# Will this change to a Trainium2 kernel pass its check?

The kernel runs 3 model parts in a row (starcoder3, gmlpb, pe) on the 8 cores of one Trainium2 chip. It is written with Tile and Bass and kept as a source tree under src/, which a build step joins into one file. The check builds it, runs it in the instruction-level simulator with the race detector on, and compares the outputs with a reference. The source before the change passes.

## The change

~~~diff
--- a/src/common/arena.py
+++ b/src/common/arena.py
@@ -7,7 +7,7 @@
     "turned": (2, 3),
     "mixed": 4,
     "beside": (5, 6, 7),
-    "first_norm": (0, 1, 2, 3),
+    "first_norm": (0, 1, 2, 3, 4),
     "queries": (0, 1, 2, 3, 4, 5),
     "rotation": (6, 7),
     "turn_a": (1, 2, 3),
--- a/src/common/attention.py
+++ b/src/common/attention.py
@@ -8,6 +8,7 @@
     def __init__(self, k, scores, weights, turned, banks, small):
         self.k, self.scores, self.weights, self.turned, self.banks, self.small = k, scores, weights, turned, banks, small
         self.count, self.out_credit, self.last = 0, {}, {}
+        self.outs = set()
     def begin(self, tile):
         k, width, keys = self.k, 128 * tile.n, tile.keys()
         scores = k.bank(self.scores.take(k.PE))[:, 0:width]
@@ -47,6 +48,7 @@
     def product(self, tile):
         k, pT = self.k, self.pT(tile)
         k.PE.wait(tile.ready, self.out_credit.get(tile.bank))
+        self.outs.add(tile.bank)
         for j in range(tile.n):
             last = k.pe.matmul(tile.out(), tile.value(j), pT[:, j, :], start=j == 0, stop=j == tile.n - 1)
         tile.done = k.PE.mark(last)
--- a/src/common/flip.py
+++ b/src/common/flip.py
@@ -13,10 +13,10 @@
     if on_act:
         return k.ACT.mark(k.act.activation(out, in_, ACT.Identity, bias=bias, scale=gain))
     return k.DVE.mark(k.dve.tensor_scalar(out, in_, gain, bias, OP.mult, OP.add))
-def turn_rows(k, own, n, blocks, ready, gain, bias, banks, on_act=False):
-    rows, bank = n.shape[0], banks.take(k.PE)
+def turn_rows(k, own, block, blocks, ready, gain, bias, banks, on_act=False):
+    rows, bank = own.shape[-1], banks.take(k.PE)
     k.PE.wait(ready)
-    view, turned = flip(k, bank, [n[:, b, :] for b in blocks], k.mem["ident"][:], rows)
+    view, turned = flip(k, bank, [block(b) for b in blocks], k.mem["ident"][:], rows)
     (k.ACT if on_act else k.DVE).wait(turned)
     for i, b in enumerate(blocks):
         point = affine_copy(k, on_act, own[:, i, :], view[:, i, :], gain(b), bias(b))
--- a/src/common/norm_rows.py
+++ b/src/common/norm_rows.py
@@ -1,11 +1,13 @@
 from src.common.kern import OP
 EPS = 1e-5
-def row_stats(k, x, stats, mv, ready=None, eps=EPS):
-    dve, (rows, width) = k.DVE, x.shape
-    n = width // 512
-    for i in range(n):
+def row_stats(k, pieces, stats, mv, ready=None, eps=EPS):
+    dve, n = k.DVE, len(pieces)
+    for i, piece in enumerate(pieces):
+        x = piece()
+        rows = x.shape[0]
         dve.wait(ready[i] if ready else None)
-        dve.mark(k.dve.bn_stats(stats[:rows, i, :], x[:, 512 * i : 512 * i + 512]))
+        last = k.dve.bn_stats(stats[:rows, i, :], x)
+    dve.mark(last)
     dve.wait_own()
     dve.mark(k.dve.bn_aggr(mv[:rows, :], stats[:rows, 0:n, :]))
     dve.wait_own()
@@ -14,14 +16,8 @@
     rows, cols = variance.shape
     k.POOL.wait(k.DVE.mark(k.dve.tensor_scalar(variance, variance, eps, None, OP.add)))
     return k.POOL.mark(k.pool.tensor_tensor(variance, variance, k.mem["minus_half"][:rows, :cols], OP.pow))
-def center_scale(k, out, x, mv, ready, pieces=1):
+def center_scale(k, out, x, mv, ready=None):
     k.DVE.wait(ready)
-    rows, width = x.shape
-    n = width // pieces
-    points = []
-    for i in range(pieces):
-        cols = slice(n * i, n * i + n)
-        args = mv[:rows, 0:1], mv[:rows, 1:2], OP.subtract, OP.mult
-        points.append(k.DVE.mark(k.dve.tensor_scalar(out[:, cols], x[:, cols], *args)))
-    return points
+    rows = x.shape[0]
+    return k.DVE.mark(k.dve.tensor_scalar(out, x, mv[:rows, 0:1], mv[:rows, 1:2], OP.subtract, OP.mult))
 
--- a/src/common/rows.py
+++ b/src/common/rows.py
@@ -1,10 +1,7 @@
 from concourse import bass
 P, OWN = 128, 16
-def own_rows(k, out, dram, tiles):
-    pairs = []
-    for n, t in enumerate(tiles):
-        pairs.append((out[OWN * n : OWN * n + OWN, :], dram[bass.ds(k.pid * OWN + P * t, OWN), :]))
-    return pairs
+def own_rows(k, dram, cols):
+    return dram.rearrange("(t q) f -> t q f", q=P)[:, bass.ds(k.pid * OWN, OWN), cols]
 def natural(by_core, first, n):
     cols = by_core[:, :, OWN * first : OWN * (first + n)]
     return cols.rearrange("q c (t p) -> q t c p", p=OWN)
--- a/src/common/setup.py
+++ b/src/common/setup.py
@@ -12,7 +12,8 @@
         at(f"vec{page}", [128, 128], F32, offset + 512 * page, ("start", "end"))
     at("small", [128, 64], F32, offset + 1024, ("start", "end"))
     at("minus_half", [128, 8], F32, offset + 1280, ("start", "end"))
-    return offset + 1312
+    at("scratch", [128, 8], F32, offset + 1312, ("start", "end"))
+    return offset + 1344
 def matrices(k):
     m = k.mem
     with section(k, "identity"):
@@ -37,6 +38,9 @@
         cols = k.vec.columns(name)
         point = k.ACT.mark(k.act.mul(cols, cols, factor))
     k.over(point, bank, f"vec{page}")
+def table(k, function):
+    with section(k, f"table_{function}"):
+        k.ACT.mark(k.act.activation(k.mem["scratch"][:, 0:1], k.mem["minus_half"][:, 0:1], function))
 def warm(k, n, name, bank=7):
     with section(k, f"warm_{name}"):
         for i in range(n):
--- a/src/common/weave.py
+++ b/src/common/weave.py
@@ -29,7 +29,6 @@
             next(it)
         att.over()
         banks.over(k)
-        for bank, point in att.out_credit.items():
-            k.over(point, bank)
-        k.over([(line, line.count, k.section_id) for line in (k.PE, k.ACT) if line.count], mix)
+        ends = [(line, line.count, k.section_id) for line in (k.PE, k.ACT) if line.count]
+        k.over(ends, mix, *(bank for bank in att.outs if bank in k.touched))
 
--- a/src/gmlpb/rows.py
+++ b/src/gmlpb/rows.py
@@ -7,15 +7,15 @@
 def stats(k, b, x):
     with section(k, f"gm_rowstats{b}"):
         small = k.mem["small"]
-        row_stats(k, x(), small[0:ROWS, 0:6].rearrange("p (n s) -> p n s", s=6), small[0:ROWS, 48:50])
+        row_stats(k, [x], small[0:ROWS, 0:6].rearrange("p (n s) -> p n s", s=6), small[0:ROWS, 48:50])
 def turn(k, b, x):
     m = k.mem
     with section(k, f"gm_turn{b}"):
         turns = Ring([0])
-        (ready,) = center_scale(k, m["gm_rows_n"][:], x(), m["small"][0:ROWS, 48:50], None)
+        ready = center_scale(k, m["gm_rows_n"][:], x(), m["small"][0:ROWS, 48:50])
         gain, bias = (lambda i: k.vec(f"gm_g_a{b}", i)), (lambda i: k.vec(f"gm_b_a{b}", i))
-        n = m["gm_rows_n"][:].rearrange("r (k p) -> r k p", p=128)
-        k.over(turn_rows(k, m["gm_h_own"], n, range(KT), ready, gain, bias, turns), "gm_h_own")
+        block = lambda i: m["gm_rows_n"][:, 128 * i : 128 * i + 128]
+        k.over(turn_rows(k, m["gm_h_own"], block, range(KT), ready, gain, bias, turns), "gm_h_own")
         turns.over(k)
 def add_bias(k, b, x):
     with section(k, f"gm_bias{b}"):
--- a/src/pe/enter.py
+++ b/src/pe/enter.py
@@ -6,17 +6,17 @@
     with section(k, "pe_stats"):
         small = k.mem["small"]
         stats_ = small[:, 0:6].rearrange("p (n s) -> p n s", s=6)
-        row_stats(k, k.mem["gm_y"][0:ROWS, :], stats_, small[:, 48:50])
+        row_stats(k, [lambda: k.mem["gm_y"][0:ROWS, :]], stats_, small[:, 48:50])
 def norm(k):
     m = k.mem
     with section(k, "pe_in"):
-        (ready,) = center_scale(k, m["pe_n"][:], m["gm_y"][0:ROWS, :], m["small"][:, 48:50], None)
+        ready = center_scale(k, m["pe_n"][:], m["gm_y"][0:ROWS, :], m["small"][:, 48:50])
         points, gain, bias = [], (lambda i: k.vec("pe_g_a", i)), (lambda i: k.vec("pe_b_a", i))
-        n, banks = m["pe_n"][:].rearrange("r (k p) -> r k p", p=P), Ring([0, 1])
+        block, banks = (lambda i: m["pe_n"][:, P * i : P * i + P]), Ring([0, 1])
         for half in range(2):
             own = m["pe_h_own"][:, 4 * half : 4 * half + 4, :]
             shifted = [(lambda i, f=f: f(4 * half + i)) for f in (gain, bias)]
-            points.append(turn_rows(k, own, n, range(4), ready, *shifted, banks, on_act=half == 1))
+            points.append(turn_rows(k, own, block, range(4), ready, *shifted, banks, on_act=half == 1))
         banks.over(k)
         k.over(points, "pe_h_own")
 def tables(k):
--- a/src/pe/layer.py
+++ b/src/pe/layer.py
@@ -1,15 +1,17 @@
 from src.common.exchange import meeting
+from src.common.kern import ACT
 from src.common.order import Ring, section
 from src.common.parts import Parts
 from src.common.root import LastOutput, Output
+from src.common.setup import table
 from src.gmlpb import rows
 from src.pe import attend, enter, loads, mlp, owned, qkv
 from src.pe.config import COLS, TILES
 def early_loads(k):
     k.stream.send([loads.tables(k), loads.w_qkv(k), loads.weights(k, "o")])
 def late_loads(k):
+    k.stream.send([loads.repeated(k, "pe_scales", ("ls_a", "ls_m")), loads.repeated(k, "pe_bias", ("b_o", "b_down"))])
     k.stream.send([loads.weights(k, "up"), loads.weights(k, "down")])
-    k.stream.send([loads.repeated(k, "pe_scales", ("ls_a", "ls_m")), loads.repeated(k, "pe_bias", ("b_o", "b_down"))])
 def send_parts(k, meet):
     for t in range(TILES):
         meet.scatter_rows(k.mem[f"pe_recv{t}"][:], k.mem[f"pe_part{t}"][:])
@@ -30,6 +32,7 @@
     k.rest.fill("pe_h")
     late_loads(k)
     qkv.run(k)
+    table(k, ACT.Exp)
     k.rest.fill("pe_qkv")
     recv = [m[f"pe_recv{t}"][:] for t in range(TILES)]
     high = [k.rest.output(range(2)), k.rest.output(range(2, 5))]
@@ -46,6 +49,7 @@
             owned.norm(k, ready, turns)
             sums.over(k)
             turns.over(k)
+        table(k, ACT.Gelu_apprx_tanh)
         meet.gather_turned(m["pe_h2"][:], m["pe_h2_own"])
         owned.base(k, 1, lambda cols: m["pe_x4"][:, cols])
         k.rest.fill("pe_h2")
--- a/src/pe/owned.py
+++ b/src/pe/owned.py
@@ -26,13 +26,15 @@
 def norm(k, ready, turns):
     m, small = k.mem, k.mem["small"]
     mv, last = small[:, 50:52], {}
-    rstd = row_stats(k, m["pe_x4"][:], small[:, 12:24].rearrange("p (n s) -> p n s", s=6), mv, ready)
-    scaled = center_scale(k, m["pe_n2"][:], m["pe_x4"][:], mv, rstd, pieces=2)
+    half = [lambda name, i=i: m[name][:, 512 * i : 512 * i + 512] for i in range(2)]
+    pieces = [lambda i=i: half[i]("pe_x4") for i in range(2)]
+    rstd = row_stats(k, pieces, small[:, 12:24].rearrange("p (n s) -> p n s", s=6), mv, ready)
+    scaled = [center_scale(k, half[i]("pe_n2"), half[i]("pe_x4"), mv, rstd) for i in range(2)]
     gain, bias = (lambda b: k.vec("pe_g_m", b)), (lambda b: k.vec("pe_b_m", b))
     for g in range(2):
         own, blocks = m["pe_h2_own"][:, 4 * g : 4 * g + 4, :], range(4 * g, 4 * g + 4)
-        n = m["pe_n2"][:].rearrange("r (k p) -> r k p", p=128)
-        point = turn_rows(k, own, n, blocks, scaled[g], gain, bias, turns, on_act=g == 1)
+        block = lambda b: m["pe_n2"][:, 128 * b : 128 * b + 128]
+        point = turn_rows(k, own, block, blocks, scaled[g], gain, bias, turns, on_act=g == 1)
         last[point[0]] = point
     k.over(list(last.values()), "pe_h2_own")
     assert KT == 8
--- a/src/starcoder3/config.py
+++ b/src/starcoder3/config.py
@@ -5,7 +5,10 @@
 KT = WIDTH // P
 TILES, WINDOW_TILES = 5, 4
 UP_BLOCKS = HIDDEN // CORES // P
-GROUPS = (5, 5, 7, 7)
+PIECE = 6
+PIECES = KT // PIECE
+GROUPS = (5, 5, 5, 5, 4)
+LAST = len(GROUPS) - 1
 HALF = KT // 2
 COLS = WIDTH // 512
 ROWS = 16 * TILES
@@ -18,6 +21,10 @@
         self.at = slice(first, first + n)
 A, B = Chunk("A", 0, 2), Chunk("B", 2, 3)
 CHUNKS = (A, B)
+def piece(rows, g):
+    return rows[:, P * PIECE * g : P * PIECE * (g + 1)]
+def block(rows, b):
+    return piece(rows, b // PIECE).rearrange("r (p j) -> r j p", j=PIECE)[:, b % PIECE, :]
 def group_of(groups):
     return [(g, i) for g, n in enumerate(groups) for i in range(n)]
 
--- a/src/starcoder3/layer.py
+++ b/src/starcoder3/layer.py
@@ -2,7 +2,8 @@
 from src.common.exchange import meeting
 from src.common.order import Ring, section
 from src.common.parts import Parts
-from src.common.setup import warm
+from src.common.kern import ACT
+from src.common.setup import table, warm
 from src.gmlpb import layer as gm_layer
 from src.gmlpb import loads as gm_loads
 from src.gmlpb import positions as gm_positions
@@ -10,9 +11,9 @@
 from src.gmlpb.config import OWN as GM_OWN
 from src.pe import loads as pe_loads
 from src.starcoder3 import attend, down, kv, ln1, loads, q, residual, up
-from src.starcoder3.config import A, B, COLS, TILES, UP_BLOCKS
+from src.starcoder3.config import A, B, COLS, LAST, TILES, UP_BLOCKS
 def first_loads(k):
-    k.stream.send([loads.rows(k)])
+    k.stream.send(loads.rows(k))
     k.side_stream.send([loads.affine(k), loads.vectors(k), loads.rotation(k), loads.bias_kv(k)])
     k.stream.send([load for g in range(4) for load in loads.w_kv(k, g)])
     k.stream.send([loads.w_q(k, g) for g in range(4)], max_dma_last_dim=768)
@@ -22,8 +23,9 @@
     k.stream.send([(name, dmas)] + gm_loads.biases(k))
 def queries(k):
     m = k.mem
-    with meeting(k, [m[f"sc_h{g}"][:] for g in range(4)] + [m["sc_k_raw"][:], m["sc_v"][:]]) as meet:
-        warm(k, 34, "start")
+    with meeting(k, [m[f"sc_h{g}"][:] for g in range(LAST + 1)] + [m["sc_k_raw"][:], m["sc_v"][:]]) as meet:
+        table(k, ACT.Exp)
+        warm(k, 28, "start")
         ln1.affine(k)
         ln1.run(k)
         ln1.send(k, meet)
@@ -31,7 +33,7 @@
         kv.send(k, meet)
         ln1.vectors(k)
         ln1.tables(k)
-    k.stream.hold(["sc_h3"])
+    k.stream.hold([f"sc_h{LAST}"])
     k.stream.send(loads.residual(k))
     k.stream.send([loads.w_o(k, h) for h in range(3)] + [loads.w_up(k, g) for g in range(4)])
     other_vectors(k)
@@ -80,6 +82,7 @@
     for b in range(2):
         gm_positions.permute(k, b)
 def sum_b(k):
+    table(k, ACT.Gelu_apprx_tanh)
     with section(k, "sc_sumB"):
         sums = Ring(BANKS["sums_b"])
         for j in range(COLS):
--- a/src/starcoder3/ln1.py
+++ b/src/starcoder3/ln1.py
@@ -1,33 +1,41 @@
 from src.common.arena import BANKS
-from src.common.flip import turn_rows
+from src.common.flip import flip, turn_rows
 from src.common.norm_rows import center_scale, row_stats
 from src.common.order import Ring, section
 from src.common.setup import turn_vectors
-from src.starcoder3.config import GROUPS, KT, P, SCALE, TILES, TOKENS
+from src.starcoder3.config import GROUPS, P, PIECE, PIECES, SCALE, TILES, TOKENS, block, piece
 def run(k):
     m = k.mem
     with section(k, "sc_stats"):
         small = m["small"]
         stats, mv = small[:, 0:36].rearrange("p (n s) -> p n s", s=6), small[:, 48:50]
-        row_stats(k, m["sc_x"][:], stats, mv)
+        row_stats(k, [lambda i=i: m[f"sc_x_{i // 3}"][:, 512 * (i % 3) : 512 * (i % 3) + 512] for i in range(6)], stats, mv)
     with section(k, "sc_ln1"):
-        n, banks, first = m["sc_n"], Ring(BANKS["first_norm"]), 0
-        scaled = center_scale(k, n[:], m["sc_x"][:], m["small"][:, 48:50], None, pieces=2)
+        n, banks, first, scaled = m["sc_n"], Ring(BANKS["first_norm"]), 0, []
+        gain, bias = (lambda b: k.affine("g_a", b)), (lambda b: k.affine("b_a", b))
         for g, blocks in enumerate(GROUPS):
-            gain, bias = (lambda b: k.affine("g_a", b)), (lambda b: k.affine("b_a", b))
-            own, view = m[f"sc_h_own{g}"], n[:].rearrange("r (p k) -> r k p", k=KT)
-            point = turn_rows(k, own, view, range(first, first + blocks), scaled, gain, bias, banks, on_act=g in (1, 3))
+            tiles = range(first, first + blocks)
+            while len(scaled) < min(PIECES, -(-tiles.stop // PIECE) + (g == 0)):
+                i = len(scaled)
+                x = piece(m[f"sc_x_{i // 2}"][:], i % 2)
+                scaled.append(center_scale(k, piece(n[:], i), x, m["small"][:, 48:50]))
+            own, ready = m[f"sc_h_own{g}"], scaled[(tiles.stop - 1) // PIECE]
+            point = turn_rows(k, own, lambda b: block(n[:], b), tiles, ready, gain, bias, banks, on_act=g in (1, 3))
             k.over(point, f"sc_h_own{g}")
             first += blocks
         banks.over(k)
 def affine(k):
     with section(k, "sc_affine"):
-        k.POOL.mark(k.pool.tensor_copy(k.mem["sc_affine"][:], k.mem["sc_affine_raw"][:]))
+        raw = k.mem["sc_affine_raw"][:].rearrange("r (p j) -> r j p", j=PIECE)
+        view, turned = flip(k, 5, [raw[:, j, :] for j in range(PIECE)], k.mem["ident"][:], 4 * PIECES)
+        out = k.mem["sc_affine"][:].rearrange("p i (g j) -> p i g j", j=PIECE)
+        k.ACT.wait(turned)
+        k.ACT.mark(k.act.copy(out, view.rearrange("p j (i g) -> p i g j", g=PIECES)))
 def vectors(k):
     with section(k, "sc_vectors"):
         turn_vectors(k, 0, 4, scaled=[("sc_b_q", SCALE)])
 def send(k, meet):
-    for g in range(4):
+    for g in range(len(GROUPS)):
         meet.gather_turned(k.mem[f"sc_h{g}"][:], k.mem[f"sc_h_own{g}"])
 def tables(k):
     m = k.mem
--- a/src/starcoder3/loads.py
+++ b/src/starcoder3/loads.py
@@ -1,18 +1,20 @@
 from src.common.rows import own_rows
-from src.starcoder3.config import A, B, P, TILES
-def tiles(dram):
-    return dram.rearrange("(p k) f -> p k f", p=P)
+from src.starcoder3.config import A, B, P, PIECE, PIECES, TILES, WIDTH
+def piece(dram, g):
+    return dram[P * PIECE * g : P * PIECE * (g + 1), :].rearrange("(p j) f -> p j f", p=P)
 def whole(k, name, source):
     return name, [(k.mem[name][:], source)]
 def rows(k):
-    return "sc_x", own_rows(k, k.mem["sc_x"], k.ins["starcoder3_x"], range(TILES))
+    half, x = WIDTH // 2, k.ins["starcoder3_x"]
+    return [(f"sc_x_{i}", [(k.mem[f"sc_x_{i}"][:], own_rows(k, x, slice(half * i, half * i + half)))]) for i in range(2)]
 def vectors(k):
     names = ("b_q", "b_up")
     return k.vec.loads(0, [("sc_" + name, "starcoder3_" + name) for name in names])
 def affine(k):
     out, pairs = k.mem["sc_affine_raw"], []
     for i, name in enumerate(("g_a", "b_a", "g_m", "b_m")):
-        pairs.append((out[:, i, :], k.ins["starcoder3_" + name].rearrange("(p k) -> p k", p=P)))
+        row = k.ins["starcoder3_" + name].rearrange("(g c) -> g c", g=PIECES)
+        pairs.append((out[PIECES * i : PIECES * (i + 1), :], row))
     return "sc_affine_raw", pairs
 def rotation(k):
     out = k.mem["sc_rot_raw"]
@@ -21,19 +23,20 @@
     out = k.mem["sc_bias_kv"]
     return "sc_bias_kv", [(out[:, 256 * i : 256 * i + 256], k.ins["starcoder3_" + n][:].unsqueeze(0)) for i, n in enumerate(("b_k", "b_v"))]
 def w_kv(k, g):
-    return [whole(k, f"sc_w{n}{g}", tiles(k.ins["starcoder3_w_" + n])[:, 6 * g : 6 * g + 6, :]) for n in "kv"]
+    return [whole(k, f"sc_w{n}{g}", piece(k.ins["starcoder3_w_" + n], g)) for n in "kv"]
 def w_q(k, g):
-    return whole(k, f"sc_wq{g}", tiles(k.ins["starcoder3_w_q"])[:, 6 * g : 6 * g + 6, :])
+    return whole(k, f"sc_wq{g}", piece(k.ins["starcoder3_w_q"], g))
 def w_up(k, g):
-    return whole(k, f"sc_wup{g}", tiles(k.ins["starcoder3_w_up"])[:, 6 * g : 6 * g + 6, :])
+    return whole(k, f"sc_wup{g}", piece(k.ins["starcoder3_w_up"], g))
 def w_o(k, h):
     return whole(k, f"sc_wo{h}", k.ins["starcoder3_w_o"][P * h : P * h + P, :])
 def w_down(k, b):
     return whole(k, f"sc_wdown{b}", k.ins["starcoder3_w_down"][P * b : P * b + P, :])
 def residual(k):
-    x, out = k.mem["sc_x"], []
+    out, half = [], WIDTH // 2
     for c in (A, B):
-        name, rows_ = f"sc_x1{c.name}", x[16 * c.first : 16 * c.first + c.rows, :]
-        out.append((name, [(k.mem[name][:], rows_)], "sc_x"))
+        name, rows_ = f"sc_x1{c.name}", slice(16 * c.first, 16 * c.first + c.rows)
+        pairs = [(k.mem[name][:, half * i : half * i + half], k.mem[f"sc_x_{i}"][rows_, :]) for i in range(2)]
+        out.append((name, pairs, "sc_x_0", "sc_x_1"))
     return out
 
--- a/src/starcoder3/plan.py
+++ b/src/starcoder3/plan.py
@@ -1,5 +1,5 @@
 from src.common.kern import BF16, F32
-from src.starcoder3.config import A, B, CHUNKS, COLS, GROUPS, HALF, HEADS, KT, ROWS, TILES, TOKENS, UP_BLOCKS, WIDTH
+from src.starcoder3.config import A, B, CHUNKS, COLS, GROUPS, HALF, HEADS, KT, P, PIECE, PIECES, ROWS, TILES, TOKENS, UP_BLOCKS, WIDTH
 SLOT = 6144
 RA, RB, RC, RD, RE, RF, S = 0, 31232, 61952, 92672, 129536, 147968, 166400
 def place(k, s):
@@ -31,7 +31,7 @@
         at(f"sc_high_recv{t}", [128, 512 * (COLS - 1)], BF16, RD + 5120 * t, ("gm_0", "end"))
     at("sc_affine", [128, 4, KT], F32, places["end"] + 2560, ("start", "sc_upA"))
     at("vec_rows1", [128, 128], BF16, places["end"] + 2944, ("start", "sc_upA"))
-    at("sc_affine_raw", [128, 4, KT], BF16, RC + 4 * SLOT + 1280, ("start", "sc_ln1"))
+    at("sc_affine_raw", [4 * PIECES, P * PIECE], BF16, RC + 4 * SLOT + 1280, ("start", "sc_ln1"))
     at("sc_y0", [ROWS, 512], BF16, places["end"], ("gm_0", "end"))
     return places
 def weights(at):
@@ -39,20 +39,21 @@
         at(f"sc_wk{g}", [128, 6, 256], BF16, RB + SLOT * g, ("start", "sc_kv"))
         at(f"sc_wv{g}", [128, 6, 256], BF16, RB + SLOT * g + 3072, ("start", "sc_kv"))
         at(f"sc_wq{g}", [128, 6, 384], BF16, RE + 4608 * g, ("start", "sc_q"))
-        at(f"sc_wup{g}", [128, 6, 768], BF16, RD + 9216 * g, ("start", "sc_upB"))
+        at(f"sc_wup{g}", [128, 6, 768], BF16, RD + 9216 * g, ("sc_att" if g == 3 else "start", "sc_upB"))
     for h in range(HEADS):
         at(f"sc_wo{h}", [128, WIDTH], BF16, RF + SLOT * h, ("start", "sc_collectA"))
     for b in range(UP_BLOCKS):
         base, first = (RE, "sc_att") if b < 3 else (RF, "sc_upA")
         at(f"sc_wdown{b}", [128, WIDTH], BF16, base + SLOT * (b % 3), (first, "gm_1"))
 def first_norm(at):
-    at("sc_x", [ROWS, WIDTH], BF16, RC, ("start", "sc_ln1"))
+    at("sc_x_0", [ROWS, WIDTH // 2], BF16, RC, ("start", "sc_ln1"))
+    at("sc_x_1", [ROWS, WIDTH // 2], BF16, RB + 4 * SLOT, ("start", "sc_ln1"))
     at("sc_n", [ROWS, WIDTH], BF16, RC + SLOT, ("start", "sc_ln1"))
-    own, all_ = RC + 2 * SLOT, RA
+    own, slots = RC + 2 * SLOT, (RA, RA + 6400, RA + 12800, RA + 22016, RD + 27648)
     for g, n in enumerate(GROUPS):
         at(f"sc_h_own{g}", [128, n, ROWS], BF16, own, ("start", "sc_kv"))
-        at(f"sc_h{g}", [128, 8, n, ROWS], BF16, all_ + 256 * (g == 3), ("start", "sc_q"))
-        own, all_ = own + 160 * n, all_ + 1280 * n
+        at(f"sc_h{g}", [128, 8, n, ROWS], BF16, slots[g], ("start", "sc_q"))
+        own += 160 * n
     at("sc_k_rows", [ROWS, 256], BF16, RC + 2 * SLOT + 3840, ("start", "sc_kv"))
     at("sc_k_dup", [128, 8, ROWS], BF16, RC + 2 * SLOT + 4352, ("start", "sc_kv"))
     at("sc_v_dup", [ROWS, 8, 128], BF16, RC + 3 * SLOT, ("start", "sc_kv"))
--- a/src/starcoder3/q.py
+++ b/src/starcoder3/q.py
@@ -2,7 +2,7 @@
 from src.common.order import Ring, section
 from src.common.rope import Rotation
 from src.common.rows import by_tile, natural
-from src.starcoder3.config import CHUNKS, GROUPS, HEADS, KT, P, SCALE
+from src.starcoder3.config import CHUNKS, GROUPS, HEADS, KT, LAST, P, SCALE
 def group(k, pair, g):
     m, (head, c, bank) = k.mem, pair
     out, first = by_tile(k.bank(bank)[:, 0 : c.size]), sum(GROUPS[:g])
@@ -16,7 +16,7 @@
     m = k.mem
     with section(k, "sc_q"):
         pairs = [(head, c, BANKS["queries"][2 * head + i]) for head in range(HEADS) for i, c in enumerate(CHUNKS)]
-        for g in range(3):
+        for g in range(LAST):
             for pair in pairs:
                 group(k, pair, g)
         raws, banks = Ring([f"sc_raw{i}" for i in range(3)]), Ring(BANKS["rotation"])
@@ -28,7 +28,7 @@
         for pair in pairs + [None]:
             if pair:
                 head, c, bank = pair
-                ready, psum = group(k, pair, 3), k.bank(bank)[:, 0 : c.size]
+                ready, psum = group(k, pair, LAST), k.bank(bank)[:, 0 : c.size]
             if begun:
                 (h, b), (raw, at, point) = begun
                 raws.at = at
--- a/src/starcoder3/residual.py
+++ b/src/starcoder3/residual.py
@@ -3,7 +3,7 @@
 from src.common.kern import OP
 from src.common.norm_rows import center_scale, inverse_root
 from src.common.order import Ring, section
-from src.starcoder3.config import HALF, KT, WIDTH
+from src.starcoder3.config import HALF, PIECE, WIDTH, block, piece
 def add_bias(k, chunk, name):
     x1, row = k.mem[f"sc_x1{chunk.name}"], k.ins["starcoder3_" + name][:].unsqueeze(0)
     k.pool.dma_start(out=x1[:], in_=row.to_broadcast([chunk.rows, WIDTH]), accum_op=OP.add, max_dma_last_dim=3072)
@@ -21,22 +21,21 @@
         k.DVE.mark(k.dve.bn_aggr(mv[:rows, :], k.mem["small"][:rows, 16:52].rearrange("p (n s) -> p n s", s=6)))
         k.DVE.wait_own()
         inverse_root(k, mv[:rows, 1:2])
-def scale(k, chunk):
+def scale(k, chunk, half):
     x1, n, mv = k.mem[f"sc_x1{chunk.name}"], k.mem[f"sc_n2{chunk.name}"], k.mem["small"][:, 52:54]
-    return center_scale(k, n[:], x1[:], mv, None, pieces=3)
+    return [center_scale(k, piece(n[:], g), piece(x1[:], g), mv) for g in (2 * half, 2 * half + 1)]
 def turn(k, chunk, half, ready, banks):
     own, n, points = k.mem[f"sc_h2{chunk.name}_own{half}"], k.mem[f"sc_n2{chunk.name}"], []
     gain, bias = (lambda b: k.affine("g_m", b)), (lambda b: k.affine("b_m", b))
     for i in range(2):
-        blocks = range(HALF * half + 6 * i, HALF * half + 6 * i + 6)
-        piece, view = own[:, 6 * i : 6 * i + 6, :], n[:].rearrange("r (p k) -> r k p", k=KT)
-        points.append(turn_rows(k, piece, view, blocks, ready, gain, bias, banks, i == 1))
+        blocks, out = range(HALF * half + PIECE * i, HALF * half + PIECE * (i + 1)), own[:, PIECE * i : PIECE * (i + 1), :]
+        points.append(turn_rows(k, out, lambda b: block(n[:], b), blocks, ready[i], gain, bias, banks, on_act=i == 0))
     k.over(points, f"sc_h2{chunk.name}_own{half}")
 def turn_and_send(k, chunk, meet, free, pieces=lambda half: None):
     name, banks = chunk.name, Ring(free)
     for half in range(2):
         with section(k, f"sc_turn{name}{half}"):
-            scaled = scale(k, chunk) if half == 0 else None
+            scaled = scale(k, chunk, half)
             pieces(half)
             turn(k, chunk, half, scaled, banks)
             banks.over(k)
~~~

## Review

The diff places sc_h4 at RD + 27648, which equals RD + 9216 * 3, the address of sc_wup3, and moves the start of sc_wup3 to sc_att. The hunk in src/starcoder3/layer.py changes the hold before the w_up loads. In which order does this file hold and send the loads around sc_q and sc_att?

~~~text
$ cat -n src/starcoder3/layer.py | sed -n '1,75p'
1	from src.common.arena import BANKS
2	from src.common.exchange import meeting
3	from src.common.order import Ring, section
4	from src.common.parts import Parts
5	from src.common.setup import warm
6	from src.gmlpb import layer as gm_layer
7	from src.gmlpb import loads as gm_loads
8	from src.gmlpb import positions as gm_positions
9	from src.gmlpb.config import BLOCKS as GM_BLOCKS
10	from src.gmlpb.config import OWN as GM_OWN
11	from src.pe import loads as pe_loads
12	from src.starcoder3 import attend, down, kv, ln1, loads, q, residual, up
13	from src.starcoder3.config import A, B, COLS, TILES, UP_BLOCKS
14	def first_loads(k):
15	    k.stream.send([loads.rows(k)])
16	    k.side_stream.send([loads.affine(k), loads.vectors(k), loads.rotation(k), loads.bias_kv(k)])
17	    k.stream.send([load for g in range(4) for load in loads.w_kv(k, g)])
18	    k.stream.send([loads.w_q(k, g) for g in range(4)], max_dma_last_dim=768)
19	def other_vectors(k):
20	    name, dmas = k.vec.loads(1, gm_loads.vectors(k) + pe_loads.vectors(k))
21	    dmas += k.vec.own_loads(1, gm_loads.own_vectors(k), GM_BLOCKS, GM_OWN)
22	    k.stream.send([(name, dmas)] + gm_loads.biases(k))
23	def queries(k):
24	    m = k.mem
25	    with meeting(k, [m[f"sc_h{g}"][:] for g in range(4)] + [m["sc_k_raw"][:], m["sc_v"][:]]) as meet:
26	        warm(k, 34, "start")
27	        ln1.affine(k)
28	        ln1.run(k)
29	        ln1.send(k, meet)
30	        kv.run(k)
31	        kv.send(k, meet)
32	        ln1.vectors(k)
33	        ln1.tables(k)
34	    k.stream.hold(["sc_h3"])
35	    k.stream.send(loads.residual(k))
36	    k.stream.send([loads.w_o(k, h) for h in range(3)] + [loads.w_up(k, g) for g in range(4)])
37	    other_vectors(k)
38	    for c in (A, B):
39	        residual.add_bias(k, c, "b_o")
40	    q.run(k)
41	def attention(k):
42	    m, woven = k.mem, attend.Woven(k)
43	    outs = [m[f"sc_recv{t}"][:] for t in range(TILES)] + [m[f"sc_h2{c.name}{half}"][:] for c in (A, B) for half in range(2)]
44	    with meeting(k, outs) as meet:
45	        woven.run("sc_att0", 11)
46	        attend.send(k, meet, [0, 1])
47	        def sum_piece(mixed, j):
48	            residual.collect_piece(k, A, j, woven.banks)
49	        woven.run("sc_att1", 2)
50	        woven.extra = [lambda mixed, j=j: sum_piece(mixed, j) for j in range(COLS)]
51	        woven.parts.evacuate_by(("act",))
52	        woven.run("sc_att2", 1)
53	        attend.send(k, meet, [2])
54	        k.stream.hold(["sc_recv2"])
55	        k.stream.send([loads.w_down(k, b) for b in range(3)])
56	        woven.run("sc_att3", 2)
57	        residual.norm(k, A)
58	        woven.run("sc_att4", 1)
59	        parts = Parts(k, Ring(BANKS["rest"]), ("act",))
60	        def last_pieces(half):
61	            attend.project(k, parts, TILES - 1, half)
62	            parts.banks.over(k)
63	        residual.turn_and_send(k, A, meet, BANKS["turn_a"], last_pieces)
64	        with section(k, "sc_att5"):
65	            for j in range(2, COLS):
66	                attend.project(k, parts, TILES - 1, j)
67	            parts.banks.over(k)
68	        attend.send(k, meet, range(3, TILES))
69	        residual.add_bias(k, A, "b_down")
70	        gm_layer.vectors(k)
71	        up.blocks(k, A, 0)
72	        sum_b(k)
73	        up.blocks(k, A, 1, range(3))
74	        residual.turn_and_send(k, B, meet, BANKS["turn_b"])
75	        up.blocks(k, A, 1, range(3, UP_BLOCKS))
~~~

Lines 34 to 40 hold the stream on sc_h3, send residual, w_o, w_up 0 to 3 and the other vectors, and only then run q; w_up 3 would thus stand ahead of other_vectors in program order. How does k.stream hold and send, and what does each transfer wait for? The likely home of the stream class is src/common/stream.py, named after k.stream at line 34.

~~~text
$ cat -n src/common/stream.py | sed -n '1,60p'
1	class Stream:
2	    def __init__(self, k, name, engine, depth):
3	        self.k, self.name, self.engine, self.turn = k, name, engine, 0
4	        self.held = k.tc.alloc_semaphore(f"{name}_held")
5	        self.ring = [k.tc.alloc_semaphore(f"{name}{i}") for i in range(depth)]
6	    def hold(self, names):
7	        done = {}
8	        with self.k.tc.tile_critical(name=f"{self.name}_hold{self.turn}", done=done):
9	            tensors = [self.k.mem[x][:] for x in names]
10	            self.engine.keepalive_nop([self.engine.lower_ap(x) for x in tensors])
11	            self.engine.nop().then_inc(self.held, 1)
12	            done[(self.held, 1)] = tensors
13	    def send(self, loads, **how):
14	        assert len(loads) <= len(self.ring)
15	        done = {}
16	        with self.k.tc.tile_critical(name=f"{self.name}_{self.turn}", done=done):
17	            for name, dmas, *sources in loads:
18	                sem = self.ring[self.turn % len(self.ring)]
19	                self.turn += 1
20	                for out, in_ in dmas:
21	                    self.engine.dma_start(out=out, in_=in_, **how).then_inc(sem, 16)
22	                done[(sem, 16 * len(dmas))] = [self.k.mem[x][:] for x in (name, *sources)]
~~~

Lines 14 to 22 issue each transfer inside one tile_critical per send, on ring semaphores by turn, with no wait written there. Hazards so far: sc_wup3 over sc_h4, a critical that blocks before q, the ring shifted by one turn now that sc_x comes in two loads, arrivals of sc_h4. Where does src/ define the memory behind k.mem and touched, and build the streams?

~~~text
$ grep -rnE 'Stream\(|self\.mem\b|class |touched|def over|def at\(|lifetime|alloc_semaphore|def place\(|sections?\.index|"sc_att|sc_wup|sc_h\{|sc_x\b' src
src/starcoder3/config.py:12:class Chunk:
src/starcoder3/layer.py:25:    with meeting(k, [m[f"sc_h{g}"][:] for g in range(4)] + [m["sc_k_raw"][:], m["sc_v"][:]]) as meet:
src/starcoder3/layer.py:45:        woven.run("sc_att0", 11)
src/starcoder3/layer.py:49:        woven.run("sc_att1", 2)
src/starcoder3/layer.py:52:        woven.run("sc_att2", 1)
src/starcoder3/layer.py:56:        woven.run("sc_att3", 2)
src/starcoder3/layer.py:58:        woven.run("sc_att4", 1)
src/starcoder3/layer.py:64:        with section(k, "sc_att5"):
src/starcoder3/q.py:12:        moving = natural(m[f"sc_h{g}"][:, :, i, :], c.first, c.n)
src/starcoder3/plan.py:5:def place(k, s):
src/starcoder3/plan.py:26:        at(f"sc_part{t}", [128, WIDTH], BF16, RB + SLOT * t, ("sc_att", "sc_att" if t < 2 else "sc_collectA"))
src/starcoder3/plan.py:27:        at(f"sc_recv{t}", [128, WIDTH], BF16, RC + SLOT * t, ("sc_att", "sc_collectA"))
src/starcoder3/plan.py:42:        at(f"sc_wup{g}", [128, 6, 768], BF16, RD + 9216 * g, ("start", "sc_upB"))
src/starcoder3/plan.py:46:        base, first = (RE, "sc_att") if b < 3 else (RF, "sc_upA")
src/starcoder3/plan.py:49:    at("sc_x", [ROWS, WIDTH], BF16, RC, ("start", "sc_ln1"))
src/starcoder3/plan.py:54:        at(f"sc_h{g}", [128, 8, n, ROWS], BF16, all_ + 256 * (g == 3), ("start", "sc_q"))
src/starcoder3/plan.py:64:    at("sc_q", [128, HEADS, TOKENS], BF16, s, ("sc_q", "sc_att"))
src/starcoder3/plan.py:65:    at("sc_kT", [128, TOKENS], BF16, s + 3840, ("sc_q", "sc_att"))
src/starcoder3/plan.py:66:    at("sc_v", [128, TILES, 128], BF16, s + 5120, ("sc_kv", "sc_att"))
src/starcoder3/plan.py:68:        at(f"sc_p{i}", [128, 512], BF16, s + 6400 + 1024 * i, ("sc_att", "sc_att"))
src/starcoder3/plan.py:69:        at(f"sc_pT{i}", [128, 512], BF16, s + 9472 + 1024 * i, ("sc_att", "sc_att"))
src/starcoder3/plan.py:73:    at("sc_mix", [128, HEADS, TOKENS], BF16, places["mix"], ("sc_att", "sc_collectA"))
src/starcoder3/rest.py:8:class Rest:
src/starcoder3/up.py:11:        w = m[f"sc_wup{kt // 6}"][:, kt % 6, P * b : P * b + P]
src/starcoder3/loads.py:8:    return "sc_x", own_rows(k, k.mem["sc_x"], k.ins["starcoder3_x"], range(TILES))
src/starcoder3/loads.py:28:    return whole(k, f"sc_wup{g}", tiles(k.ins["starcoder3_w_up"])[:, 6 * g : 6 * g + 6, :])
src/starcoder3/loads.py:34:    x, out = k.mem["sc_x"], []
src/starcoder3/loads.py:37:        out.append((name, [(k.mem[name][:], rows_)], "sc_x"))
src/starcoder3/attend.py:26:class Woven:
src/starcoder3/ln1.py:12:        row_stats(k, m["sc_x"][:], stats, mv)
src/starcoder3/ln1.py:15:        scaled = center_scale(k, n[:], m["sc_x"][:], m["small"][:, 48:50], None, pieces=2)
src/starcoder3/ln1.py:31:        meet.gather_turned(k.mem[f"sc_h{g}"][:], k.mem[f"sc_h_own{g}"])
src/pe/plan.py:4:def place(k, places):
src/schedule.py:15:    k.stream, k.side_stream = Stream(k, "sp", k.sp, 12), Stream(k, "act", k.act, 5)
src/common/parts.py:1:class Parts:
src/common/kern.py:9:class Kern:
src/common/kern.py:15:        self.section_id, self.touched, self.listed = 0, None, None
src/common/kern.py:16:        self.mem = Arena(nc, self.touch)
src/common/kern.py:22:        if self.touched is not None:
src/common/kern.py:23:            self.touched[name] = tensor
(68 lines in all)
~~~

The listing shows k.mem is an Arena at src/common/kern.py line 16 and the sp stream has depth 12 at src/schedule.py line 15; the section order did not show. The Arena lies likely in src/common/arena.py, which the diff also edits. How does it place, free and share overlapping tensors, and which banks do first_norm and its neighbours hold?

~~~text
$ cat -n src/common/arena.py | sed -n '1,75p'
1	import math
2	from concourse import mybir
3	from src.stages import WHEN
4	SLAB = 207 * 1024
5	BANKS = {
6	    "scores": (0, 1),
7	    "turned": (2, 3),
8	    "mixed": 4,
9	    "beside": (5, 6, 7),
10	    "first_norm": (0, 1, 2, 3),
11	    "queries": (0, 1, 2, 3, 4, 5),
12	    "rotation": (6, 7),
13	    "turn_a": (1, 2, 3),
14	    "hidden": (0, 1, 2, 3, 4, 5),
15	    "sums_b": (6, 7),
16	    "turn_b": (0, 1, 6, 7),
17	    "low": (4, 5, 6),
18	    "rest": (6, 7),
19	}
20	class Placed:
21	    def __init__(self, name, handle, touch):
22	        self.name, self.handle, self.touch, self.shape = name, handle, touch, handle.shape
23	    def __getitem__(self, key):
24	        self.touch(self.name, self.handle)
25	        return self.handle[key]
26	class Arena:
27	    def __init__(self, nc, touch):
28	        self.nc, self.touch = nc, touch
29	        self.base = -(-nc.sbuf_base // 32) * 32
30	        nc.alloc_sbuf_tensor("arena", [128, SLAB], mybir.dt.uint8)
31	        self.placed, self.tensors = [], {}
32	    def place(self, name, shape, dtype, offset, life):
33	        size, life = math.prod(shape[1:]) * mybir.dt.size(dtype), (WHEN[life[0]], WHEN[life[1]])
34	        assert offset % 32 == 0 and offset + size <= SLAB, (name, offset, size)
35	        for other, at, length, lives in self.placed:
36	            apart = at + length <= offset or offset + size <= at or lives[1] < life[0] or life[1] < lives[0]
37	            assert apart, f"{name} {offset, size, life} meets {other} {at, length, lives}"
38	        self.placed.append((name, offset, size, life))
39	        handle = self.nc.alloc_sbuf_tensor_at(name, list(shape), dtype, offset=self.base + offset)
40	        self.tensors[name] = Placed(name, handle, self.touch)
41	    def __getitem__(self, name):
42	        return self.tensors[name]
~~~

The earlier listing placed Kern, with touched, section_id and the Arena, in src/common/kern.py from line 9. The diff changes marks in row_stats and the over call of weave, which lean on it. What do over and touch do with the tensors touched in a section?

~~~text
$ cat -n src/common/kern.py | sed -n '1,75p'
1	from concourse import mybir
2	from src.common.arena import Arena
3	from src.common.order import Line
4	BF16, F32 = mybir.dt.bfloat16, mybir.dt.float32
5	OP, ACT = mybir.AluOpType, mybir.ActivationFunctionType
6	AX = mybir.AxisListType
7	CORES = 8
8	EVERYONE = [list(range(CORES))]
9	class Kern:
10	    def __init__(self, tc, ins, outs):
11	        self.tc, self.nc, self.ins, self.outs = tc, tc.nc, ins, outs
12	        nc = tc.nc
13	        self.pe, self.act, self.dve, self.pool, self.sp = nc.tensor, nc.scalar, nc.vector, nc.gpsimd, nc.sync
14	        self.pid = nc.sync.partition_id()
15	        self.section_id, self.touched, self.listed = 0, None, None
16	        self.mem = Arena(nc, self.touch)
17	        self.banks = [nc.alloc_psum_tensor(f"bank{i}", [128, 512], F32) for i in range(8)]
18	        engines = (("pe", nc.tensor), ("act", nc.scalar), ("dve", nc.vector), ("pool", nc.gpsimd))
19	        self.lines = [Line(self, engine, name + "_line") for name, engine in engines]
20	        self.PE, self.ACT, self.DVE, self.POOL = self.lines
21	    def touch(self, name, tensor):
22	        if self.touched is not None:
23	            self.touched[name] = tensor
24	    def over(self, points, *names):
25	        points = points if isinstance(points, list) else [points]
26	        if all(point[2] == self.section_id for point in points):
27	            for name in names:
28	                self.listed[name] = points
29	    def affine(self, name, tile):
30	        i = ("g_a", "b_a", "g_m", "b_m").index(name)
31	        return self.mem["sc_affine"][:, i, tile : tile + 1]
32	    def bank(self, i):
33	        self.touch(i, self.banks[i])
34	        return self.banks[i][:]
35	    def bank16(self, i):
36	        return self.bank(i).bitcast(BF16)
~~~

Arena asserts alignment, the slab size and that two tensors are apart in bytes or in stage life, and checks no access order; Kern lists touched tensors, while Line and section sit in src/common/order.py by the import. Line 36 of src/starcoder3/layer.py still sends w_up 3 before q.run at line 40. What does a section declare to Tile for touched tensors, and how do mark, wait and over order reads?

~~~text
$ cat -n src/common/order.py | sed -n '1,80p'
1	from contextlib import contextmanager
2	class Line:
3	    def __init__(self, k, engine, name):
4	        self.k, self.engine, self.count = k, engine, 0
5	        self.sem = k.tc.alloc_semaphore(name)
6	    def mark(self, instruction):
7	        instruction.then_inc(self.sem, 1)
8	        self.count += 1
9	        return self, self.count, self.k.section_id
10	    def wait(self, *points):
11	        for point in points:
12	            if isinstance(point, list):
13	                self.wait(*point)
14	            elif point and point[2] == self.k.section_id:
15	                self.engine.wait_ge(point[0].sem, point[1])
16	    def wait_own(self):
17	        self.engine.wait_ge(self.sem, self.count)
18	class Ring:
19	    def __init__(self, buffers):
20	        self.buffers, self.credit, self.turn, self.at = list(buffers), [None] * len(buffers), 0, 0
21	    def take(self, writer):
22	        self.at = self.turn % len(self.buffers)
23	        self.turn += 1
24	        writer.wait(self.credit[self.at])
25	        return self.buffers[self.at]
26	    def free(self, points, at=None):
27	        self.credit[self.at if at is None else at] = points
28	    def over(self, k):
29	        for name, points in zip(self.buffers, self.credit):
30	            if points:
31	                k.over(points, name)
32	@contextmanager
33	def section(k, name):
34	    k.section_id += 1
35	    for line in k.lines:
36	        line.count = 0
37	    k.touched, k.listed, done = {}, {}, {}
38	    with k.tc.tile_critical(name=name, done=done):
39	        yield
40	        for name, tensor in k.touched.items():
41	            points = k.listed.get(name) or [(line, line.count) for line in k.lines if line.count]
42	            for point in points:
43	                done.setdefault((point[0].sem, point[1]), []).append(tensor[:])
44	        for line in k.lines:
45	            if line.count:
46	                done.setdefault((line.sem, line.count), [])
47	    k.touched = k.listed = None
~~~

How does Tile order criticals over tensors whose addresses overlap?

~~~text
$ grep -rnE 'tile_critical|overlap|keepalive_nop|alloc_sbuf_tensor_at' docs
(library or docs, not printed)
~~~

The search pointed to docs/trainium-docs/programming-models/02-tile.md lines 118 to 160; line 154 there counts tensors that alloc_sbuf_tensor_at placed on shared bytes under different names (own SBTensorHandles excepted) as aliases, ordered at the edges of sections with done=. Which order does Tile keep between an early alias write and a later read?

~~~text
$ cat -n docs/trainium-docs/programming-models/02-tile.md | sed -n '114,172p'
(library or docs, not printed)
~~~

By page lines 153 and 154, at the edges of sections with done=, such aliases are ordered as overlapping accesses to one tensor would be, so a later sc_q read would wait for the earlier w_up 3 load instead of preceding it. Which operand does q.py read for the last group, and what does that section wait for before it?

~~~text
$ cat -n src/starcoder3/q.py | sed -n '1,50p'
1	from src.common.arena import BANKS
2	from src.common.order import Ring, section
3	from src.common.rope import Rotation
4	from src.common.rows import by_tile, natural
5	from src.starcoder3.config import CHUNKS, GROUPS, HEADS, KT, P, SCALE
6	def group(k, pair, g):
7	    m, (head, c, bank) = k.mem, pair
8	    out, first = by_tile(k.bank(bank)[:, 0 : c.size]), sum(GROUPS[:g])
9	    for i in range(GROUPS[g]):
10	        kt = first + i
11	        w = m[f"sc_wq{kt // 6}"][:, kt % 6, P * head : P * head + P]
12	        moving = natural(m[f"sc_h{g}"][:, :, i, :], c.first, c.n)
13	        product = k.pe.matmul(out, w, moving, start=kt == 0, stop=kt == KT - 1)
14	    return k.PE.mark(product)
15	def run(k):
16	    m = k.mem
17	    with section(k, "sc_q"):
18	        pairs = [(head, c, BANKS["queries"][2 * head + i]) for head in range(HEADS) for i, c in enumerate(CHUNKS)]
19	        for g in range(3):
20	            for pair in pairs:
21	                group(k, pair, g)
22	        raws, banks = Ring([f"sc_raw{i}" for i in range(3)]), Ring(BANKS["rotation"])
23	        rotation = Rotation(k, "half_turn", raws, [f"sc_turn{i}" for i in range(4)], banks)
24	        for c in CHUNKS:
25	            raw, cols = natural(m["sc_k_raw"][:], c.first, c.n), c.cols
26	            rotation.finish(m["sc_kT"][:, cols], raw, None, m["sc_cos"][:, cols], m["sc_sin"][:, cols], by_tile)
27	        begun = None
28	        for pair in pairs + [None]:
29	            if pair:
30	                head, c, bank = pair
31	                ready, psum = group(k, pair, 3), k.bank(bank)[:, 0 : c.size]
32	            if begun:
33	                (h, b), (raw, at, point) = begun
34	                raws.at = at
35	                out = m["sc_q"][:, h, b.cols]
36	                rotation.finish(out, raw, point, m["sc_cos"][:, b.cols], m["sc_sin"][:, b.cols])
37	            if pair:
38	                raw, point = rotation.start(psum, ready, k.vec("sc_b_q", head), SCALE)
39	                begun = (head, c), (raw, raws.at, point)
40	                k.over(point, bank)
41	        banks.over(k)
~~~

Line 12 of src/starcoder3/q.py reads sc_h of each group, and lines 17 to 31 hold no wait that precedes the w_up 3 load; with LAST = 4 line 31 reads sc_h4 after that load in program order. Does the library detect a read of bytes whose last writer used another overlapping tensor, and what does it report?

~~~text
$ grep -rnE 'stale|uninitiali[sz]ed (read|memory)|[Rr]ead of (unwritten|uninit)|overlap.?kill|another tensor|different tensor|overwritten by|was killed|no longer live' lib/concourse
(library or docs, not printed)
~~~

That search over lib/concourse showed no line about a checked read of reused bytes, so detection is not shown. Does the simulator or its race detector, under src's alloc_sbuf_tensor_at placement, track which tensor wrote each byte, perhaps under words such as owner, poison or unwritten?

~~~text
$ grep -rnE 'unwritten|never written|[Uu]ninit|poison|bytes? (it|that) (does|do) not own|last writer|owner of (the )?bytes|reads? .*(released|reused|freed) |InvalidRead|BadRead|detect_uninit' lib/concourse/bass_interp.py
(library or docs, not printed)
~~~

Line 1258 of lib/concourse/bass_interp.py names poison at allocation; no line printed there shows ownership of reused bytes. That leaves open how a read of sc_h4 after the w_up 3 load is reported. Do the library lines name a check that a read tensor was the last writer of its bytes?

~~~text
$ grep -rnE '([Rr]ead|[Aa]ccess)[a-z]* .{0,80}(invalidat|overwritten|clobbered|not been written|not written|undefined|no writer|without a write|before (it is|being|any) writ|aliasing|replaced by)' lib/concourse
(library or docs, not printed)
~~~

The last search showed no ownership check in lib/concourse, so its reporting stays unread. The deciding order is read: src/starcoder3/layer.py lines 34 to 40 load sc_wup3 before q.run, and src/starcoder3/q.py line 12 reads sc_h4 there. Still open are the shifted semaphore ring, the sc_x_1 slot, the new bank 4 and the marks in row_stats. What does the check report for this kernel?

## Verdict

1. The change makes five groups and puts sc_h4 at RD + 27648, the bytes of sc_wup3 (RD + 9216 * 3). The plan moves the life of sc_wup3 to sc_att, but src/starcoder3/layer.py line 36 still sends w_up 3 before q.run at line 40.
2. Before, sc_wup3 lay at the same RD + 27648 but the sc_h tiles lay in RA, so that early load touched no bytes of the rows that q reads.
3. Now line 34 holds the stream only until sc_h4 has arrived. Stream.send (src/common/stream.py lines 13 to 22) adds no wait for sc_q. Arena.place (src/common/arena.py lines 35 to 37) compares declared lives, not the moment of the load.
4. By docs/trainium-docs/programming-models/02-tile.md lines 153 and 154, at the edges of sections with done=, Tile orders accesses to tensors that alloc_sbuf_tensor_at placed on shared bytes under different names (own SBTensorHandles excepted) as it would overlapping accesses to one tensor. The load therefore waits for earlier accesses of sc_h4, and sc_q, later in program order, waits for the load. No race or cycle follows from this order.
5. src/starcoder3/q.py lines 12 and 31, with LAST = 4, then read sc_h4. Its 8 * 4 * 80 * 2 = 5120 bytes lie inside the 9216 bytes of sc_wup3, so they hold weights. This weighs most and likely fires as a bad read; if the simulator does not notice, likely wrong values.
6. Open and weighed lower: the shifted semaphore ring, the sc_x_1 slot, bank 4, and the single mark in row_stats.

Forecast: bad read.

## The check

~~~text
tile_stack_starcoder3_gmlpb_pe.py: 50 modules, 1833 lines
E   concourse.bass_interp.WorkerFailure: Worker process crashed during simulation: 1 (exit code 1), 2 (exit code 1), 3 (exit code 1), 4 (exit code 1), 5 (exit code 1), 6 (exit code 1), 7 (exit code 1), 8 (exit code 1)
E   Worker 1 raised RuntimeError: Attempt to read data for sbuf tensor timed_kernel/sc_h4_146 (id: 57) accessed memory that's potentially conflicting with
E     - timed_kernel/sc_wup3_124 (debug: Some(OpDebugInfo(OpDebugInfoData { op_name: None, tensorizer_id: None, filename: Some("tile_stack_starcoder3_gmlpb_pe.py"), lineno: Some(46), bass_funcname: Some("common_arena__Arena.place"), kernel_name: Some("test_tile_stack_starcoder3_gmlpb_pe:timed_kernel"), 
E    [len(self.mem_ids) = 233]
E   caused by RuntimeError: in instruction I-889: OpDebugInfo(OpDebugInfoData { op_name: None, tensorizer_id: None, filename: Some("tile_stack_starcoder3_gmlpb_pe.py"), lineno: Some(1568), bass_funcname: Some("starcoder3_q__group"), kernel_name: Some("test_tile_stack_starcoder3_gmlpb_pe:timed_kernel"), 
E   (The other workers' errors are in this exception's `raised`, and on stderr.)
1 failed
~~~

## Finding the cause

The output names sc_h4 read in q group with sc_wup3 as the conflicting writer, as the order of lines 36 and 40 implied. A later send of w_up 3 would make the sp engine wait for sc_q. Which other code uses the sp engine or its stream, and where are the tiles of the last group read?

~~~text
$ grep -rnE 'k\.sp\b|nc\.sync|(^|[^_])stream\.(send|hold)|sc_h\{|sc_wup|loads\.w_up|other_vectors' src
src/starcoder3/layer.py:16:    k.stream.send(loads.rows(k))
src/starcoder3/layer.py:18:    k.stream.send([load for g in range(4) for load in loads.w_kv(k, g)])
src/starcoder3/layer.py:19:    k.stream.send([loads.w_q(k, g) for g in range(4)], max_dma_last_dim=768)
src/starcoder3/layer.py:20:def other_vectors(k):
src/starcoder3/layer.py:23:    k.stream.send([(name, dmas)] + gm_loads.biases(k))
src/starcoder3/layer.py:26:    with meeting(k, [m[f"sc_h{g}"][:] for g in range(LAST + 1)] + [m["sc_k_raw"][:], m["sc_v"][:]]) as meet:
src/starcoder3/layer.py:36:    k.stream.hold([f"sc_h{LAST}"])
src/starcoder3/layer.py:37:    k.stream.send(loads.residual(k))
src/starcoder3/layer.py:38:    k.stream.send([loads.w_o(k, h) for h in range(3)] + [loads.w_up(k, g) for g in range(4)])
src/starcoder3/layer.py:39:    other_vectors(k)
src/starcoder3/layer.py:56:        k.stream.hold(["sc_recv2"])
src/starcoder3/layer.py:57:        k.stream.send([loads.w_down(k, b) for b in range(3)])
src/starcoder3/layer.py:79:    k.stream.hold(["sc_recv4"])
src/starcoder3/layer.py:80:    k.stream.send([loads.w_down(k, b) for b in range(3, UP_BLOCKS)])
src/starcoder3/q.py:12:        moving = natural(m[f"sc_h{g}"][:, :, i, :], c.first, c.n)
src/starcoder3/plan.py:42:        at(f"sc_wup{g}", [128, 6, 768], BF16, RD + 9216 * g, ("sc_att" if g == 3 else "start", "sc_upB"))
src/starcoder3/plan.py:55:        at(f"sc_h{g}", [128, 8, n, ROWS], BF16, slots[g], ("start", "sc_q"))
src/starcoder3/up.py:11:        w = m[f"sc_wup{kt // 6}"][:, kt % 6, P * b : P * b + P]
src/starcoder3/loads.py:30:    return whole(k, f"sc_wup{g}", piece(k.ins["starcoder3_w_up"], g))
src/starcoder3/ln1.py:39:        meet.gather_turned(k.mem[f"sc_h{g}"][:], k.mem[f"sc_h_own{g}"])
src/pe/layer.py:11:    k.stream.send([loads.tables(k), loads.w_qkv(k), loads.weights(k, "o")])
src/pe/layer.py:13:    k.stream.send([loads.repeated(k, "pe_scales", ("ls_a", "ls_m")), loads.repeated(k, "pe_bias", ("b_o", "b_down"))])
src/pe/layer.py:14:    k.stream.send([loads.weights(k, "up"), loads.weights(k, "down")])
src/schedule.py:15:    k.stream, k.side_stream = Stream(k, "sp", k.sp, 12), Stream(k, "act", k.act, 5)
src/common/kern.py:13:        self.pe, self.act, self.dve, self.pool, self.sp = nc.tensor, nc.scalar, nc.vector, nc.gpsimd, nc.sync
src/common/kern.py:14:        self.pid = nc.sync.partition_id()
src/common/root.py:11:        self.k.sp.dma_start(out=self.out, in_=rows, cond=self.k.pid == 0)
src/common/root.py:23:        self.k.sp.dma_start(out=out, in_=buffer[:], cond=self.k.pid == 0)
src/gmlpb/layer.py:15:        k.stream.send(loads.w_in(k, b) + loads.w_out(k, b) + [loads.positions(k, b)])
src/gmlpb/layer.py:16:    k.stream.send(loads.late_biases(k))
~~~

The result shows sp used by the stream and by src/common/root.py lines 11 and 23, and sc_h reads in q.py line 12; the kv module did not match. After q.run comes attention with a meeting from src/common/exchange.py, imported in src/starcoder3/layer.py. Does meeting or its sends make any engine wait on sp or its stream?

~~~text
$ cat -n src/common/exchange.py | sed -n '1,60p'
1	from contextlib import contextmanager
2	from concourse import mybir
3	from concourse.libnrt import PhysicalAddress, get_dma_mask_from_physical, logical_to_physical_core_id
4	from src.common.kern import CORES, EVERYONE
5	class Meeting:
6	    def __init__(self, k, cc):
7	        self.k, self.cc, self.turn = k, cc, 0
8	    def to_root(self, out, pieces):
9	        sem = self.cc.sems[self.turn]
10	        self.turn += 1
11	        for arm in self.k.tc.SwitchCoreId([mybir.EngineType.Pool]):
12	            rank = arm.logical % CORES
13	            places = [logical_to_physical_core_id(arm.logical - rank + r, arm.node_id_4) for r in range(CORES)]
14	            root = PhysicalAddress.from_phys(places[0], node_id=arm.node_id_4)
15	            masks = [get_dma_mask_from_physical(place, places[0]) for place in places]
16	            target = dict(remote_sem=sem, pid=root.pnc, routing_id=root.rid, dma_engine_mask=masks[rank])
17	            for piece, rows in pieces:
18	                self.cc.remote_dma(piece(rank), rows, **target)
19	            if rank == 0:
20	                arrivals = sum(bin(mask).count("1") for mask in masks) * len(pieces)
21	                self.cc.wait_inc(sem, arrivals, acquire=[out])
22	    def exchange(self, out, mine, whole=None, **pattern):
23	        sem = self.cc.sems[self.turn]
24	        self.turn += 1
25	        n = self.cc.remote_dma_broadcast_einops(out, mine, remote_sem=sem, **pattern)
26	        self.cc.wait_inc(sem, n, acquire=[out if whole is None else whole])
27	    def gather(self, out, mine, pattern):
28	        self.exchange(out, mine, repeat=pattern)
29	    def scatter(self, out, mine, pattern):
30	        self.exchange(out, mine, rearrange=pattern)
31	    def gather_turned(self, all_, own):
32	        self.gather(all_.rearrange("q c b t -> q c (b t)"), own[:].rearrange("q b t -> q (b t)"), "R q f -> S q R f")
33	    def scatter_rows(self, received, parts):
34	        self.scatter(received, parts, "R (S p) f -> S (R p) f")
35	@contextmanager
36	def meeting(k, outs, stream=None, n=None):
37	    with k.tc.collective(replica_groups=EVERYONE, shared_outs=outs, sems=n or len(outs), stream=stream) as cc:
38	        one = Meeting(k, cc)
39	        yield one
40	        assert one.turn == (n or len(outs)), "a semaphore of the meeting is not used"
~~~

src/starcoder3/layer.py also imports a kv module and runs it before the hold; the grep for sc_h with a brace did not list it. Which sc_h groups does kv read, and in which section?

~~~text
$ cat -n src/starcoder3/kv.py | sed -n '1,50p'
1	from src.common.flip import flip
2	from src.common.order import section
3	from src.starcoder3.config import GROUPS, KT, ROWS, TILES, group_of
4	PSUM, TURNED = 6, 7
5	def run(k):
6	    m = k.mem
7	    with section(k, "sc_kv"):
8	        psum = k.bank(PSUM)[0:ROWS, :]
9	        k.pe.matmul(psum, m["ones"][0:1, 0:ROWS], m["sc_bias_kv"][:], start=True, stop=False)
10	        for kt, (g, i) in enumerate(group_of(GROUPS)):
11	            for which, name in enumerate("kv"):
12	                w, out = m[f"sc_w{name}{kt // 6}"][:, kt % 6, :], psum[:, 256 * which : 256 * which + 256]
13	                product = k.pe.matmul(out, m[f"sc_h_own{g}"][:, i, :], w, start=False, stop=which == 1 and kt == KT - 1)
14	        product = k.PE.mark(product)
15	        rows = m["sc_k_rows"]
16	        k.DVE.wait(product)
17	        copied = k.DVE.mark(k.dve.tensor_copy(rows[:], psum[:, 0:256]))
18	        k.PE.wait(copied)
19	        view, turned = flip(k, TURNED, [rows[:, 128 * g : 128 * g + 128] for g in range(2)], m["ident"][:], ROWS)
20	        values = psum[:, 256:512].rearrange("r (g d) -> r g d", g=2).unsqueeze(2).to_broadcast([ROWS, 2, 4, 128])
21	        k.ACT.wait(product, copied)
22	        done = k.ACT.mark(k.act.copy(m["sc_v_dup"][:].rearrange("r (g n) d -> r g n d", g=2), values))
23	        k.over(done, "sc_v_dup", PSUM)
24	        k.DVE.wait(turned)
25	        dup = m["sc_k_dup"][:].rearrange("q (g n) t -> q g n t", g=2)
26	        done = k.DVE.mark(k.dve.tensor_copy(dup, view.unsqueeze(2).to_broadcast([128, 2, 4, ROWS])))
27	        k.over(done, "sc_k_dup", TURNED)
28	def send(k, meet):
29	    m = k.mem
30	    own = m["sc_v_dup"][:].rearrange("r s d -> r (s d)").rearrange_multi_partition("(t p) f -> t p f", t=TILES)
31	    meet.scatter(m["sc_k_raw"][:], m["sc_k_dup"][:].rearrange("q s t -> q (s t)"), "R q (S t) -> S q R t")
32	    meet.scatter(m["sc_v"][:], own, "R t p (S f) -> S (R p) t f")
~~~

The moved life of sc_wup3 in src/starcoder3/plan.py starts at sc_att, whose number comes from WHEN, imported from src/stages.py by src/common/arena.py line 3. Where does sc_att stand relative to sc_q and sc_upA in that order, so that a send right after q.run fits the declared life?

~~~text
$ cat -n src/stages.py | sed -n '1,30p'
1	STAGES = """start sc_ln1 sc_kv sc_q sc_att sc_collectA sc_upA sc_upB gm_0 gm_1
2	pe_in pe_att pe_mid pe_mlp end""".split()
3	WHEN = {name: i for i, name in enumerate(STAGES)}
~~~

src/starcoder3/kv.py line 13 reads the own rows, meeting issues its exchanges without a stream here, and src/stages.py lines 1 and 2 put sc_att directly after sc_q. The declared life of sc_wup3 thus begins where sc_h4 ends. Does a separate send of w_up 3 after q.run remove the conflict that the check named, and does the rest then pass?

The message names a read of sc_h4 in q group over bytes last written through sc_wup3. The change puts sc_h4 at RD + 27648 = RD + 9216 * 3 (src/starcoder3/plan.py, the slots of first_norm, read in the diff, and line 42) and starts the life of sc_wup3 at sc_att. But src/starcoder3/layer.py line 38 still sends all four w_up groups before q.run. The hold on line 36 waits for the arrival of sc_h4, not for its reader, so the transfer of w_up 3 lands on the arrived rows. Tile keeps this program order at the section edges for these two, which alloc_sbuf_tensor_at placed on shared bytes under different names (02-tile.md line 154), and the last group of sc_q (src/starcoder3/q.py line 12) then reads weights. The new slot RD + 27648 set it off. Sending w_up 3 after q.run matches the declared life.

~~~diff
--- a/src/starcoder3/layer.py
+++ b/src/starcoder3/layer.py
@@ -35,11 +35,12 @@
         ln1.tables(k)
     k.stream.hold([f"sc_h{LAST}"])
     k.stream.send(loads.residual(k))
-    k.stream.send([loads.w_o(k, h) for h in range(3)] + [loads.w_up(k, g) for g in range(4)])
+    k.stream.send([loads.w_o(k, h) for h in range(3)] + [loads.w_up(k, g) for g in range(3)])
     other_vectors(k)
     for c in (A, B):
         residual.add_bias(k, c, "b_o")
     q.run(k)
+    k.stream.send([loads.w_up(k, 3)])
 def attention(k):
     m, woven = k.mem, attend.Woven(k)
     outs = [m[f"sc_recv{t}"][:] for t in range(TILES)] + [m[f"sc_h2{c.name}{half}"][:] for c in (A, B) for half in range(2)]
~~~

The conflict between sc_h4 and sc_wup3 should go away, because the transfer of w_up 3 then follows the last read of sc_h4 in program order and Tile makes it wait. The kernel likely builds without a cycle and passes; the hazards left open in the review are the remaining risk.

~~~text
tile_stack_starcoder3_gmlpb_pe.py: 50 modules, 1834 lines
Relative error of output 0 in the simulator: 5.286e-03
Relative error of output 1 in the simulator: 7.846e-03
Relative error of output 2 in the simulator: 8.315e-03
1 passed
~~~

The fix was run again with one part left out at a time (lines of the changed kernel):
- src/starcoder3/layer.py:38: needed; without it: E   concourse.bass_interp.WorkerFailure: Worker process crashed during simulation: 1 (exit code 1), 2 (exit code 1), 3 (exit code 1), 4 (exit code 1), 5 (exit code 1), 8 (exit code 1)
- src/starcoder3/layer.py:43: needed; without it: E   concourse.bass_interp.WorkerFailure: Worker process crashed during simulation: 1 (exit code 1), 2 (exit code 1), 3 (exit code 1), 4 (exit code 1), 5 (exit code 1), 6 (exit code 1), 7 (exit code 1)

## Why

The change places sc_h4 at RD + 27648, where sc_wup3 lies, and starts the declared life of sc_wup3 at sc_att, but src/starcoder3/layer.py still sends w_up 3 before q.run. The weights thus lie on the gathered rows when src/starcoder3/q.py line 12 reads them: the failing run names that read of sc_h4 against sc_wup3. With w_up 3 taken out of the early send and sent after q.run, the kernel passed; with either part of the patch left out it failed, though only worker crashes are printed there. The runs do not isolate which wait put the load ahead of the read. In these versions, the check failed where w_up 3, sharing bytes with sc_h4, was sent before q.run, and passed where it shared none with the sc_h tiles or was sent only after q.run.

Read before the verdict: src/starcoder3/layer.py:1-75, src/common/stream.py:1-60, src/common/arena.py:1-75, src/common/kern.py:1-75, src/common/order.py:1-80, docs/trainium-docs/programming-models/02-tile.md:114-172, src/starcoder3/q.py:1-50.
